# Will this change to a Trainium2 kernel pass its check?

The kernel runs 3 model parts in a row (fastc, vitl, phimoe) on the 8 cores of one Trainium2 chip. It is written with Tile and Bass and kept as a source tree under src/, which a build step joins into one file. The check builds it, runs it in the instruction-level simulator with the race detector on, and compares the outputs with a reference. The source before the change passes.

## The change

~~~diff
--- a/src/schedule.py
+++ b/src/schedule.py
@@ -67,7 +67,7 @@
     stream.start(15, behind=(v.mix_got,))
     own = Own(m, v)
     with opened(m, [h.last_got[:, :, :]], 1, "last") as cc:
-        project(m, v, h)
+        project(m, v, h, own)
         last_to_all(m, h, cc)
     with opened(m, [h.shares[:, :, :]], 1) as cc:
         last_mlp(m, v, h, own)
--- a/src/vitl/last.py
+++ b/src/vitl/last.py
@@ -6,7 +6,6 @@
     nc, pe, act, dve, rows = m.nc, m.pe, m.act, m.dve, slice(LAST, LAST + ROWS)
     with section(m, "vl_last") as done:
         own.begin(done)
-        own.up(12)
         ps = [m.arena.bank(6)[:, ROWS * j : ROWS * j + ROWS] for j in range(4)]
         for j in range(4):
             for k in range(8):
--- a/src/vitl/mlp.py
+++ b/src/vitl/mlp.py
@@ -5,20 +5,21 @@
 class Own:
     def __init__(self, m, v):
         self.m, self.v, self.t, self.piece, self.k = m, v, 0, 0, 0
-    def begin(self, done):
-        self.done, self.banks, self.made, self.used = done, Banks(self.m, (0, 1, 2, 3)), {}, {}
+    def begin(self, done, banks=(0, 1, 2, 3)):
+        self.done, self.banks, self.made, self.used = done, Banks(self.m, banks), {}, {}
     def end(self):
         for tick, tensor in self.used.values():
             self.done.at(tick, tensor)
     def use(self, tick, *tensors):
         for t in tensors:
             self.used[tick[0], id(t)] = tick, t
-    def up(self, n):
+    def up(self, n, hT={}):
         m, v, nc = self.m, self.v, self.m.nc
         for t in range(self.t, self.t + n):
             b, w = self.banks.take(), v.up[t // 8]
             ps = m.arena.bank(b)[:, 0:128]
             for i, k in enumerate(in_turn(8)):
+                m.pe.wait(hT.get(k))
                 last = nc.tensor.matmul(ps, lhsT=w[:, k, t % 8 * 128 : t % 8 * 128 + 128], rhs=v.hT[:, k, :], start=i == 0, stop=i == 7)
             ready = m.pe.did(last)
             m.act.wait(ready)
--- a/src/vitl/project.py
+++ b/src/vitl/project.py
@@ -29,7 +29,7 @@
             last = nc.tensor.matmul(ps, lhsT=v.mixT[:, k, :], rhs=v.wo[:, k, cols], start=False, stop=n == 7)
         v.norm.part(m, 0, c, ps, pe.did(last))
     return x
-def project(m, v, h):
+def project(m, v, h, own):
     nc, pe, act, dve, s = m.nc, m.pe, m.act, m.dve, v.norm
     with section(m, "vl_project") as done:
         turner = Turner(m, done, v.mixT, 128)
@@ -42,15 +42,19 @@
         done.at(pe.now(), s.xn[0])
         done.at(act.now(), s.xn[0], v.shift, *s.own(), m.arena.pairs[2])
         ticks = turner.scaled(v.hT, 8, lambda k: v.cols("g_m", k), lambda k: v.cols("b_m", k))
-        keep_warm(m, 5)
+        done.at(ticks[3], v.cols.cols)
+        done.at(ticks[7], v.cols.cols)
+        keep_warm(m, 2)
         dve.wait(ticks[3], ticks[7])
         sent = dve.did(nc.vector.tensor_copy(out=h.last_send[:, :, :], in_=v.hT[:, :, LAST : LAST + ROWS]))
         done.at(sent, h.last_send)
         for ps, cols in x:
             dve.did(nc.vector.tensor_tensor(v.xb[:, cols], ps, v.b_down[:, cols], ALU.add))
-        done.pe = [m.const.ident, m.const.pick, m.arena.pairs[0]]
-        done.act = [v.mixT, v.cols.cols]
-        done.dve = [v.mixT, v.cols.cols, v.xb, v.b_down, v.shift, *s.own(), *s.xn, *m.arena.pairs[1:3]]
+        own.begin(done, (0, 1, 3))
+        own.up(12, dict(enumerate(ticks)))
+        own.end()
+        done.pe = [m.const.ident, m.const.pick]
+        done.dve = [v.xb, v.b_down, v.shift, *s.own(), *s.xn, *m.arena.pairs[1:3]]
         done.pool = [s.rstd, s.mv, m.const.half]
 def last_to_all(m, h, cc):
     cc.from_core(m, 7, h.last_got[:, :, :], h.last_send[:, :, :])
~~~

## Review

The change moves own.up(12) from the vl_last section into vl_project, with banks 0, 1, 3 and per-k waits on hT ticks, and drops several done entries. What does project in src/vitl/project.py do before and after the moved call, and which banks do x and the turner hold?

~~~text
$ cat -n src/vitl/project.py | sed -n '1,65p'
1	from src.common.consts import add_row
2	from src.common.engines import section
3	from src.common.names import ALU
4	from src.common.norms import Turner, in_turn
5	from src.common.warm import keep_warm
6	from src.phimoe.config import LAST, ROWS
7	from src.vitl.config import EPS, SLOPE
8	def turn_bias(m, v):
9	    nc, dve, b = m.nc, m.dve, v.cols.at["b_up"]
10	    with section(m, "vl_bias") as done:
11	        both = v.cols.cols[:, b : b + 32].unsqueeze(1).to_broadcast([128, 2, 32])
12	        dve.wait(dve.did(nc.vector.tensor_scalar(v.up2[:, :, :], both, SLOPE, None, ALU.mult)))
13	        pid, twice = m.pid_dve, v.up2[:, :, :].rearrange("p a t -> p (a t)")
14	        for t, u, n in ((0, pid, 4), (4, (pid & 6) + ((pid + 1) & 1), 4), (8, (pid & 6) + 2, 24)):
15	            dve.did(nc.vector.tensor_copy(out=v.b_up[:, t : t + n], in_=twice[:, m.ds(u * 4, n)]))
16	        done.dve = [v.cols.cols, v.up2, v.b_up]
17	def add_mix(m, v, turner):
18	    nc, pe = m.nc, m.pe
19	    x = [(m.arena.bank(b)[:, 0:n], slice(c, c + n)) for b, c, n in ((4, 0, 512), (5, 512, 256), (2, 768, 256))]
20	    for ps, cols in x:
21	        add_row(m, ps, v.b_o[:, cols], 0, 128)
22	        y0 = slice(cols.start % 512, (cols.stop - 1) % 512 + 1)
23	        nc.tensor.matmul(ps, lhsT=m.const.ident[:, :], rhs=v.xr[:, y0], start=False, stop=False)
24	    turner.flip(lambda k: v.mix_got[:, k, :], 8)
25	    mixT = turner.plain(v.mixT[:, :, :], 8)
26	    for c, (ps, cols) in enumerate(x):
27	        for n, k in enumerate(in_turn(8)):
28	            pe.wait(mixT[k])
29	            last = nc.tensor.matmul(ps, lhsT=v.mixT[:, k, :], rhs=v.wo[:, k, cols], start=False, stop=n == 7)
30	        v.norm.part(m, 0, c, ps, pe.did(last))
31	    return x
32	def project(m, v, h):
33	    nc, pe, act, dve, s = m.nc, m.pe, m.act, m.dve, v.norm
34	    with section(m, "vl_project") as done:
35	        turner = Turner(m, done, v.mixT, 128)
36	        x = add_mix(m, v, turner)
37	        done.at(pe.now(), v.mix_got, v.b_o, v.xr, v.mixT, v.wo, *m.arena.pairs[1:3])
38	        ready = s.by_both(m, x, EPS, v.shift)
39	        keep_warm(m, 9)
40	        turner.home = v.hT
41	        turner.flip(lambda k: s.xn[0][:, 128 * k : 128 * k + 128], 8, ready)
42	        done.at(pe.now(), s.xn[0])
43	        done.at(act.now(), s.xn[0], v.shift, *s.own(), m.arena.pairs[2])
44	        ticks = turner.scaled(v.hT, 8, lambda k: v.cols("g_m", k), lambda k: v.cols("b_m", k))
45	        keep_warm(m, 5)
46	        dve.wait(ticks[3], ticks[7])
47	        sent = dve.did(nc.vector.tensor_copy(out=h.last_send[:, :, :], in_=v.hT[:, :, LAST : LAST + ROWS]))
48	        done.at(sent, h.last_send)
49	        for ps, cols in x:
50	            dve.did(nc.vector.tensor_tensor(v.xb[:, cols], ps, v.b_down[:, cols], ALU.add))
51	        done.pe = [m.const.ident, m.const.pick, m.arena.pairs[0]]
52	        done.act = [v.mixT, v.cols.cols]
53	        done.dve = [v.mixT, v.cols.cols, v.xb, v.b_down, v.shift, *s.own(), *s.xn, *m.arena.pairs[1:3]]
54	        done.pool = [s.rstd, s.mv, m.const.half]
55	def last_to_all(m, h, cc):
56	    cc.from_core(m, 7, h.last_got[:, :, :], h.last_send[:, :, :])
~~~

The diff shows Own.up only in part. What do the full Own.up and its later users in src/vitl/mlp.py record, wait for and put in done?

~~~text
$ cat -n src/vitl/mlp.py | sed -n '1,80p'
1	from src.common.engines import Banks, section
2	from src.common.names import ACT, ALU
3	from src.common.norms import in_turn
4	from src.vitl.config import PIECES, SLOPE
5	class Own:
6	    def __init__(self, m, v):
7	        self.m, self.v, self.t, self.piece, self.k = m, v, 0, 0, 0
8	    def begin(self, done):
9	        self.done, self.banks, self.made, self.used = done, Banks(self.m, (0, 1, 2, 3)), {}, {}
10	    def end(self):
11	        for tick, tensor in self.used.values():
12	            self.done.at(tick, tensor)
13	    def use(self, tick, *tensors):
14	        for t in tensors:
15	            self.used[tick[0], id(t)] = tick, t
16	    def up(self, n):
17	        m, v, nc = self.m, self.v, self.m.nc
18	        for t in range(self.t, self.t + n):
19	            b, w = self.banks.take(), v.up[t // 8]
20	            ps = m.arena.bank(b)[:, 0:128]
21	            for i, k in enumerate(in_turn(8)):
22	                last = nc.tensor.matmul(ps, lhsT=w[:, k, t % 8 * 128 : t % 8 * 128 + 128], rhs=v.hT[:, k, :], start=i == 0, stop=i == 7)
23	            ready = m.pe.did(last)
24	            m.act.wait(ready)
25	            self.made[t] = m.act.did(nc.scalar.activation(out=v.hid[t // 8][:, t % 8, :], in_=ps, func=ACT.Silu, scale=SLOPE, bias=v.b_up[:, t : t + 1]))
26	            self.banks.give(b, self.made[t])
27	            self.use(ready, w, v.hT, m.arena.pairs[b // 2])
28	            self.use(self.made[t], v.hid[t // 8], v.b_up, m.arena.pairs[b // 2])
29	        self.t += n
30	    def down(self, n):
31	        m, v, nc = self.m, self.v, self.m.nc
32	        for i in range(n):
33	            (first, width, b), k = PIECES[self.piece], self.k
34	            ps, pair = m.arena.bank(b)[:, 0:width], m.arena.pairs[b // 2]
35	            m.pe.wait(self.made.get(k), None if k else self.banks.free.get(b))
36	            last = nc.tensor.matmul(ps, lhsT=v.hid[k // 8][:, k % 8, :], rhs=v.down[k // 8][:, k % 8, first : first + width], start=k == 0, stop=k == 31)
37	            self.k = (k + 1) % 32
38	            if k % 8 == 7 or i == n - 1:
39	                ready = m.pe.did(last)
40	                self.use(ready, v.hid[k // 8], v.down[k // 8], pair)
41	            if k == 31:
42	                m.dve.wait(ready)
43	                y1 = v.y1[self.piece]
44	                made = m.dve.did(nc.vector.scalar_tensor_tensor(y1[:, :], ps, 1 / SLOPE, v.xb[:, first : first + width], ALU.mult, ALU.add))
45	                self.use(made, y1, v.xb, pair)
46	                self.piece += 1
47	def rest(m, v, own, n):
48	    with section(m, "vl_rest") as done:
49	        own.begin(done)
50	        own.down(n)
51	        own.end()
~~~

The helper names section, Turner, Banks, keep_warm and in_turn appear in the diff without their definitions. In which files and lines of src are they defined?

~~~text
$ grep -rnE '(class|def) (section|Turner|Banks|keep_warm|in_turn|opened|Done|Engine|Arena|Norm|Stream|did|wait|now|at|own|part|cols|scaled|pairs|bank)\b' src
src/common/warm.py:8:def keep_warm(m, n, bank=0):
src/common/arena.py:4:class Arena:
src/common/arena.py:10:    def at(self, name, shape, dtype):
src/common/arena.py:22:    def bank(self, i):
src/common/engines.py:5:    def did(self, ins):
src/common/engines.py:9:    def wait(self, *ticks):
src/common/engines.py:17:    def now(self):
src/common/engines.py:19:class Done:
src/common/engines.py:22:    def at(self, tick, *tensors):
src/common/engines.py:26:def section(m, name):
src/common/engines.py:42:class Banks:
src/common/stream.py:17:class Stream:
src/common/exchange.py:47:def opened(m, outs, sends, stream=None):
src/common/norms.py:2:class Norm:
src/common/norms.py:13:    def part(self, m, g, c, x, ready):
src/common/norms.py:47:    def own(self):
src/common/norms.py:49:def in_turn(tiles, alone=False):
src/common/norms.py:52:class Turner:
src/common/norms.py:81:    def scaled(self, out, tiles, gain, bias, func=ACT.Identity, alone=False):
src/fastc/state.py:73:    def cols(self, key, k=0):
~~~

The lines show x on banks 4, 5 and 2, and the moved call would issue Own.up on banks 0, 1 and 3 after the call of scaled. What do did, wait, now, Done.at, section and Banks do in src/common/engines.py?

~~~text
$ cat -n src/common/engines.py | sed -n '1,75p'
1	from contextlib import contextmanager
2	class Line:
3	    def __init__(self, sem, engine):
4	        self.engine, self.sem, self.n, self.seen = engine, sem, 0, {}
5	    def did(self, ins):
6	        ins.then_inc(self.sem, 1)
7	        self.n += 1
8	        return self, self.n
9	    def wait(self, *ticks):
10	        for tick in ticks:
11	            if tick is None:
12	                continue
13	            line, n = tick
14	            if self.seen.get(line, 0) < n:
15	                self.engine.wait_ge(line.sem, n)
16	                self.seen[line] = n
17	    def now(self):
18	        return self, self.n
19	class Done:
20	    def __init__(self):
21	        self.pe, self.act, self.dve, self.pool, self.more = [], [], [], [], {}
22	    def at(self, tick, *tensors):
23	        line, n = tick
24	        self.more.setdefault((line.sem, n), []).extend(tensors)
25	@contextmanager
26	def section(m, name):
27	    lines = {"pe": m.pe, "act": m.act, "dve": m.dve, "pool": m.pool}
28	    for line in lines.values():
29	        line.n, line.seen = 0, {}
30	    done, table = Done(), {}
31	    with m.tc.tile_critical(name=name, done=table):
32	        yield done
33	        for key, line in lines.items():
34	            tensors = getattr(done, key)
35	            assert line.n > 0 or not tensors, (name, key)
36	            if line.n:
37	                table.setdefault((line.sem, line.n), []).extend(whole(t) for t in tensors)
38	        for key, tensors in done.more.items():
39	            table.setdefault(key, []).extend(whole(t) for t in tensors)
40	def whole(t):
41	    return t[(slice(None),) * len(t.shape)]
42	class Banks:
43	    def __init__(self, m, banks):
44	        self.m, self.banks, self.turn, self.free = m, banks, 0, {}
45	    def take(self):
46	        b = self.banks[self.turn % len(self.banks)]
47	        self.turn += 1
48	        self.m.pe.wait(self.free.get(b))
49	        return b
50	    def give(self, b, tick):
51	        self.free[b] = tick
~~~

The grep placed Norm, in_turn and Turner in src/common/norms.py. Which banks, pairs and scratch do Norm and Turner write, and on which engines?

~~~text
$ cat -n src/common/norms.py | sed -n '1,80p'
1	from src.common.names import ACT, ALU, BF16, F32
2	class Norm:
3	    def __init__(self, m, name, rows, groups, width, first=0):
4	        self.rows, self.groups, self.width, self.p = rows, groups, width, slice(first, first + rows)
5	        self.parts = 1 if width <= 512 else 3
6	        at = m.arena.at
7	        self.stats = at(name + "_stats", [128, groups, self.parts, 6], F32)
8	        self.mv = at(name + "_mv", [128, groups, 2], F32)
9	        self.rstd = at(name + "_rstd", [128, groups], F32)
10	        self.xn = [at(f"{name}_xn{g}", [128, width], BF16) for g in range(groups)]
11	    def clear(self, m):
12	        return m.pool.did(m.nc.gpsimd.memset(self.mv[:, :, :], 1.0))
13	    def part(self, m, g, c, x, ready):
14	        m.dve.wait(ready)
15	        self.last = m.dve.did(m.nc.vector.bn_stats(out=self.stats[self.p, g, c, :], in_=x))
16	    def measure(self, m, g, eps):
17	        nc, dve, pool, p = m.nc, m.dve, m.pool, self.p
18	        dve.wait(self.last)
19	        dve.wait(dve.did(nc.vector.bn_aggr(out=self.mv[p, g, :], in_=self.stats[p, g, :, :])))
20	        pool.wait(dve.did(nc.vector.tensor_scalar(self.mv[p, g, 1:2], self.mv[p, g, 1:2], eps, None, ALU.add)))
21	        return pool.did(nc.gpsimd.tensor_tensor(self.rstd[:, g : g + 1], self.mv[:, g, 1:2], m.const.half[:, 0:1], ALU.pow))
22	    def rows_of(self, g):
23	        return self.mv[self.p, g, 0:1], self.rstd[self.p, g : g + 1]
24	    def apply(self, m, g, x, eps, root=None):
25	        m.dve.wait(root or self.measure(m, g, eps))
26	        return m.dve.did(m.nc.vector.tensor_scalar(self.xn[g][self.p, :], x, *self.rows_of(g), ALU.subtract, ALU.mult))
27	    def by_both(self, m, x, eps, shift):
28	        mean, root = self.rows_of(0)
29	        m.dve.wait(self.measure(m, 0, eps))
30	        m.act.wait(m.dve.did(m.nc.vector.scalar_tensor_tensor(shift[self.p, :], mean, -1.0, root, ALU.mult, ALU.mult)))
31	        for ps, cols in x[1:]:
32	            second = m.dve.did(m.nc.vector.tensor_scalar(self.xn[0][self.p, cols], ps, mean, root, ALU.subtract, ALU.mult))
33	        ps, cols = x[0]
34	        first = m.act.did(m.nc.scalar.activation(out=self.xn[0][self.p, cols], in_=ps, func=ACT.Identity, scale=root, bias=shift[self.p, :]))
35	        return first, second
36	    def norm(self, m, g, x, eps, ready):
37	        self.part(m, g, 0, x, ready)
38	        return self.apply(m, g, x, eps)
39	    def norm_both(self, m, made, eps):
40	        x0, t = made[0]()
41	        self.part(m, 0, 0, x0, t)
42	        root = self.measure(m, 0, eps)
43	        x1, t1 = made[1]()
44	        first = self.apply(m, 0, x0, eps, root)
45	        self.part(m, 1, 0, x1, t1)
46	        return [first, self.apply(m, 1, x1, eps)]
47	    def own(self):
48	        return [self.stats, self.mv, self.rstd]
49	def in_turn(tiles, alone=False):
50	    half = tiles // 2
51	    return list(range(tiles)) if alone else [k for j in range(half) for k in (half + j, j)]
52	class Turner:
53	    def __init__(self, m, done, home, rows, p=None):
54	        self.m, self.done, self.home, self.rows, self.p, self.free = m, done, home, rows, p or slice(0, 128), {}
55	        self.pitch = self.p.stop - self.p.start
56	    def flip(self, src, tiles, xn=None, first=6):
57	        m, half, ticks = self.m, tiles // 2, []
58	        for i in range(2):
59	            m.pe.wait(*(xn if xn and isinstance(xn[0], tuple) else (xn,)), self.free.get(first + i))
60	            for j in range(half):
61	                to = m.arena.bank16(first + i)[:, j * self.pitch : (j + 1) * self.pitch]
62	                t = m.nc.tensor.transpose(to, src(i * half + j), m.const.ident[self.p, self.p])
63	            ticks.append(m.pe.did(t))
64	        self.flipped = first, ticks
65	        self.done.at(ticks[1], m.arena.pairs[first // 2])
66	        return self.flipped
67	    def _bank(self, b, half):
68	        return self.m.arena.bank16(b)[:, 0 : half * self.pitch].rearrange("p (k t) -> p k t", t=self.pitch)
69	    def _read(self, b, tick):
70	        self.free[b] = tick
71	        self.done.at(tick, self.m.arena.pairs[b // 2], self.home)
72	    def plain(self, out, tiles, of=None):
73	        m, half, ticks, (first, flipped) = self.m, tiles // 2, [], of or self.flipped
74	        for i, line in enumerate((m.act, m.dve)):
75	            line.wait(flipped[i])
76	            src, dst = self._bank(first + i, half)[:, :, 0 : self.rows], out[:, i * half : (i + 1) * half, :]
77	            t = line.did(m.nc.scalar.copy(out=dst, in_=src) if i == 0 else m.nc.vector.tensor_copy(out=dst, in_=src))
78	            self._read(first + i, t)
79	            ticks += [t] * half
80	        return ticks
~~~

The grep placed Arena in src/common/arena.py. How do pairs and banks map, and where do named tensors of the arena lie?

~~~text
$ cat -n src/common/arena.py | sed -n '1,60p'
1	from src.common.memory import FIXED_AT, PLAN, RING_AT, SLAB, SLOT, verify
2	from src.common.names import BF16, F32
3	BANK = 512
4	class Arena:
5	    def __init__(self, nc):
6	        self.nc, self.sizes = nc, {}
7	        self.base = (nc.sbuf_base + 31) // 32 * 32
8	        self.slab = nc.alloc_sbuf_tensor("slab", [128, SLAB // 4], F32)
9	        self.pairs = [nc.alloc_psum_tensor(f"banks{2 * i}{2 * i + 1}", [128, 2, BANK], F32) for i in range(4)]
10	    def at(self, name, shape, dtype):
11	        size = 4 if dtype == F32 else 2
12	        for n in shape[1:]:
13	            size *= n
14	        self.sizes[name] = size
15	        return self.nc.alloc_sbuf_tensor_at(name, shape, dtype, offset=self.base + PLAN[name][0])
16	    def on(self, name, shape, dtype, offset):
17	        assert RING_AT <= offset < FIXED_AT + SLOT
18	        return self.nc.alloc_sbuf_tensor_at(name, shape, dtype, offset=self.base + offset)
19	    def check(self):
20	        assert self.sizes.keys() == PLAN.keys(), self.sizes.keys() ^ PLAN.keys()
21	        verify(self.sizes)
22	    def bank(self, i):
23	        return self.pairs[i // 2][:, i % 2, :]
24	    def bank16(self, i):
25	        return self.bank(i).bitcast(BF16)
~~~

The diff shows that project now receives own at line 70 of src/schedule.py, inside the opened block of last_got. Which sections and stream starts come before and after project there?

~~~text
$ cat -n src/schedule.py | sed -n '1,80p'
1	from src.common.exchange import in_written_order, on_core_0, opened
2	from src.common.names import BF16, SP
3	from src.common.stream import Stream
4	from src.fastc import attend as fc_attend
5	from src.fastc.conv import conv
6	from src.fastc.config import EPS
7	from src.fastc.ffn import ffn, then_norm
8	from src.fastc.final import rows_plan, second_group, store_rows, then_out, to_next, turn_out
9	from src.fastc.qkv import queries_keys, to_heads, values, values_to_heads
10	from src.fastc.start import Meanwhile, load_small, other_diagonals, start
11	from src.fastc.state import Fastc
12	from src.phimoe import attend as ph_attend
13	from src.phimoe.leave import collect, leave, mix_to_all, y2_of_all
14	from src.phimoe.prepare import prepare, turn_keys
15	from src.phimoe.rows import shares_to_all
16	from src.phimoe.state import Phimoe
17	from src.vitl import attend as vl_attend
18	from src.vitl.config import PIECES
19	from src.vitl.enter import enter
20	from src.vitl.fold import Fold, fold_bias_now
21	from src.vitl.last import last_mlp
22	from src.vitl.mlp import Own, rest
23	from src.vitl.project import last_to_all, project, turn_bias
24	from src.vitl.state import Vitl
25	def fastc(m, f, v, h, stream):
26	    start(m, f, stream)
27	    ffn(m, f, f.xin, "f1", f.f1up, f.f1down, Meanwhile(m, f), then_norm(m, f, EPS), 3)
28	    with opened(m, [f.qT[0:64, :], f.kT[0:64, :]], 2) as cc:
29	        queries_keys(m, f)
30	        cc.send(*to_heads(f))
31	    with opened(m, [f.V[:, :, 0:64]], 3, "values") as cc:
32	        values(m, f)
33	        cc.send(*values_to_heads(f))
34	    other_diagonals(m, f)
35	    stream.start(3, 4, 5, 6, behind=(f.kT, f.V))
36	    with opened(m, [f.mix_got[0:84, :, :]], 1) as cc:
37	        fc_attend.attend(m, f)
38	        cc.send(fc_attend.to_owners(f))
39	    stream.start(8, 9, behind=(f.mix_got,))
40	    load_small(m, f, v, h)
41	    with opened(m, [c[:, :, :, :] for c in v.c_all], 2) as cc:
42	        conv(m, f)
43	        stream.start(10, 11)
44	        ffn(m, f, f.x, "f2", f.f2up, f.f2down, Fold(m, v), then_out(m, f), 5)
45	        turn_out(m, f, 0)
46	        cc.send(to_next(f, v, 0))
47	        second_group(m, f)
48	        fold_bias_now(m, v)
49	        turn_keys(m, h, (0, 1))
50	        turn_out(m, f, 1)
51	        cc.send(to_next(f, v, 1))
52	def vitl(m, f, v, h, stream, y0_all):
53	    turn_bias(m, v)
54	    enter(m, v)
55	    stream.start(12, behind=v.c_all)
56	    plan, outs = rows_plan(f, v, y0_all)
57	    with opened(m, outs, 2, "aside") as cc:
58	        cc.point_to_point(m, plan, outs)
59	    stream.start(7, 13, 14)
60	    v.load_late(m, h)
61	    with opened(m, [v.mix_got[:, :, :]], 1) as cc:
62	        vl_attend.attend(m, v)
63	        cc.send(vl_attend.to_owners(v))
64	    store_rows(m, f, y0_all)
65	    prepare(m, h)
66	    turn_keys(m, h, (2, 3))
67	    stream.start(15, behind=(v.mix_got,))
68	    own = Own(m, v)
69	    with opened(m, [h.last_got[:, :, :]], 1, "last") as cc:
70	        project(m, v, h)
71	        last_to_all(m, h, cc)
72	    with opened(m, [h.shares[:, :, :]], 1) as cc:
73	        last_mlp(m, v, h, own)
74	        cc.send(shares_to_all(h))
75	    stream.start(16, 17, 18, behind=(h.shares,))
76	    return own
77	def phimoe(m, v, h, own):
78	    store = m.nc.sync.dma_start
79	    rows = m.outs[1][:, :].rearrange("(r p) f -> p r f", p=128)
80	    def y1_out(i):
~~~

The earlier lines of Turner ended at plain. What ticks does scaled return for each k, and which engine writes which half of hT?

~~~text
$ cat -n src/common/norms.py | sed -n '80,120p'
80	        return ticks
81	    def scaled(self, out, tiles, gain, bias, func=ACT.Identity, alone=False):
82	        m, half, ticks, (first, flipped) = self.m, tiles // 2, [], self.flipped
83	        for i in range(2):
84	            by_act = i == 0 or alone or func != ACT.Identity
85	            line = m.act if by_act else m.dve
86	            line.wait(flipped[i])
87	            for j in range(half):
88	                k, src = i * half + j, self._bank(first + i, half)[:, j, 0 : self.rows]
89	                if by_act:
90	                    t = m.nc.scalar.activation(out=out[:, k, :], in_=src, func=func, scale=gain(k), bias=bias(k))
91	                else:
92	                    t = m.nc.vector.tensor_scalar(out[:, k, :], src, gain(k), bias(k), ALU.mult, ALU.add)
93	                ticks.append(line.did(t))
94	            self._read(first + i, ticks[-1])
95	        return ticks
~~~

The lines show Own.end re-listing up, hT, hid, b_up and pairs, and Arena.at placing tensors by PLAN. Hazards: hid or b_up sharing bytes with tensors live in vl_project, a lost done entry, the per-k hT waits, banks 0, 1, 3 beside x in bank 2, and weights not yet loaded. The import in src/common/arena.py names src/common/memory.py as the source of PLAN. At which offsets and for which lifetimes are the vitl and last tensors placed there?

~~~text
$ cat -n src/common/memory.py | sed -n '1,80p'
1	STAGES = ("start", "ffn1", "heads", "attend", "conv", "ffn2", "out",
2	          "enter", "vattend", "keys", "project", "mlp",
3	          "pattend", "leave")
4	SLAB = 212_000
5	RING_AT, SLOT, RING = 61_440, 16_384, 8
6	FIXED_AT = RING_AT + RING * SLOT
7	PLAN = {
8	    "ident": (0, "start", "leave"),
9	    "minus": (256, "start", "keys"),
10	    "pick": (512, "start", "project"),
11	    "half": (1856, "start", "pattend"),
12	    "fc_early_rows": (2048, "start", "ffn1"),
13	    "fc_up_rows_f1": (6144, "start", "ffn1"),
14	    "fc_up_rows_f2": (7168, "start", "ffn1"),
15	    "fc_taps_rows": (3072, "start", "heads"),
16	    "fc_rows": (2432, "start", "heads"),
17	    "fc_bias_rows": (4096, "start", "ffn2"),
18	    "fc_angles": (9216, "start", "ffn1"),
19	    "fc_mix_got": (16000, "start", "conv"),
20	    "fc_n_stats": (18048, "start", "out"),
21	    "fc_n_mv": (18112, "start", "out"),
22	    "fc_n_rstd": (18144, "start", "out"),
23	    "fc_n_xn0": (18176, "start", "out"),
24	    "fc_n_xn1": (19200, "start", "out"),
25	    "fc_mask": (32704, "start", "conv"),
26	    "fc_xin0": (32768, "start", "ffn1"),
27	    "fc_xin1": (33792, "start", "ffn1"),
28	    "fc_rinv": (60896, "start", "attend"),
29	    "tops": (210976, "start", "vattend"),
30	    "fc_early_cols": (2304, "ffn1", "ffn1"),
31	    "fc_b_ups_f1": (2880, "ffn1", "ffn1"),
32	    "fc_b_ups_f2": (2944, "ffn1", "ffn2"),
33	    "fc_cols": (2688, "ffn1", "ffn2"),
34	    "fc_taps_cols": (3328, "ffn1", "heads"),
35	    "fc_trig": (8192, "ffn1", "ffn1"),
36	    "fc_x": (9856, "ffn1", "out"),
37	    "fc_hT": (20224, "ffn1", "ffn2"),
38	    "fc_diag": (21568, "ffn1", "conv"),
39	    "fc_trigT": (30784, "ffn1", "heads"),
40	    "fc_rot": (31424, "ffn1", "heads"),
41	    "fc_hid": (34816, "ffn1", "ffn1", "ffn2", "ffn2"),
42	    "fc_wqk": (40960, "ffn1", "heads"),
43	    "fc_qT": (53760, "ffn1", "attend"),
44	    "fc_kT": (56352, "ffn1", "attend"),
45	    "fc_V": (58912, "ffn1", "attend"),
46	    "fc_raw": (13952, "heads", "heads"),
47	    "fc_straight": (35328, "heads", "heads"),
48	    "fc_turned": (36608, "heads", "heads"),
49	    "fc_qk": (49152, "heads", "attend"),
50	    "fc_v0": (51712, "heads", "attend"),
51	    "fc_v1": (52736, "heads", "attend"),
52	    "fc_mix_send": (13952, "attend", "conv"),
53	    "fc_PT0": (32768, "attend", "attend"),
54	    "fc_PT1": (36224, "attend", "attend"),
55	    "fc_rest": (60256, "attend", "attend"),
56	    "fc_part": (60768, "attend", "attend"),
57	    "fc_bc_g_out": (6144, "conv", "out"),
58	    "fc_bc_b_out": (7168, "conv", "out"),
59	    "fc_gate": (32768, "conv", "conv"),
60	    "fc_u": (35456, "conv", "conv"),
61	    "vl_c_all0": (51200, "conv", "enter"),
62	    "vl_c_all1": (56320, "conv", "enter"),
63	    "vl_rows": (208896, "conv", "ffn2"),
64	    "vl_bv": (209984, "conv", "out"),
65	    "vl_gb16": (209408, "conv", "out"),
66	    "ph_rows": (210496, "conv", "keys"),
67	    "ph_flag": (209440, "conv", "mlp"),
68	    "vl_V": (13952, "ffn2", "vattend"),
69	    "vl_b_o": (25600, "ffn2", "project"),
70	    "fc_y00": (40960, "ffn2", "vattend"),
71	    "vl_qT": (43008, "ffn2", "vattend"),
72	    "vl_kT": (47104, "ffn2", "vattend"),
73	    "vl_cols": (209152, "ffn2", "project"),
74	    "vl_gain": (209920, "ffn2", "ffn2"),
75	    "vl_bv2": (210240, "ffn2", "enter"),
76	    "fc_cT0": (16064, "out", "enter"),
77	    "fc_cT1": (16704, "out", "enter"),
78	    "fc_y01": (41984, "out", "vattend"),
79	    "vl_bias": (209952, "out", "enter"),
80	    "vl_c": (2048, "enter", "enter"),
~~~

The import in src/schedule.py names src/vitl/state.py as the home of Vitl. How are up, hid, hT, b_up, mixT, wo, xr and xb placed, and in which slots of the stream?

~~~text
$ cat -n src/vitl/state.py | sed -n '1,80p'
1	from src.common.columns import Columns
2	from src.common.engines import section
3	from src.common.names import BF16, F32
4	from src.common.norms import Norm
5	from src.common.stream import Batch
6	from src.common.memory import RING_AT, SLOT
7	from src.vitl.config import PIECES
8	class Vitl:
9	    def __init__(self, m, stream):
10	        at, i = m.arena.at, m.ins
11	        keys = ["g_m", "b_m", "b_up", "b_q", "b_k"]
12	        self.cols = Columns(m, "vl", [(k, i["vitl_" + k]) for k in keys])
13	        self.gb16 = at("vl_gb16", [128, 2, 8], BF16)
14	        self.gain = at("vl_gain", [128, 8], F32)
15	        self.bias = at("vl_bias", [128, 2], F32)
16	        self.bv = at("vl_bv", [1, 128], BF16)
17	        self.bv2 = at("vl_bv2", [128, 128], BF16)
18	        self.rinv = at("vl_rinv", [128, 4], F32)
19	        self.c_all = [at(f"vl_c_all{j}", [128, 8, 4, 80], BF16) for j in range(2)]
20	        self.c = at("vl_c", [128, 4, 1024], BF16)
21	        self.qT = at("vl_qT", [128, 2, 1024], BF16)
22	        self.kT = at("vl_kT", [128, 2, 1024], BF16)
23	        self.V = at("vl_V", [128, 8, 2, 66], BF16)
24	        self.PT = [at(f"vl_PT{j}", [128, 8, 256], BF16) for j in range(2)]
25	        self.mix_send = at("vl_mix_send", [128, 8, 2, 64], BF16)
26	        self.mix_got = at("vl_mix_got", [128, 8, 128], BF16)
27	        self.mixT = at("vl_mixT", [128, 8, 128], BF16)
28	        self.xr = at("vl_xr", [128, 512], BF16)
29	        self.b_o = at("vl_b_o", [128, 1024], BF16)
30	        self.b_down = at("vl_b_down", [128, 1024], BF16)
31	        self.xb = at("vl_xb", [128, 1024], F32)
32	        self.norm = Norm(m, "vl_n", 128, 1, 1024)
33	        self.shift = at("vl_shift", [128, 1], F32)
34	        self.hT = at("vl_hT", [128, 8, 128], BF16)
35	        self.hid = [at(f"vl_hid{j}", [128, 8, 128], BF16) for j in range(4)]
36	        self.y1 = [at(f"vl_y1{i}", [128, width], BF16) for i, (_, width, _) in enumerate(PIECES)]
37	        self.raw, self.folded = (stream.place(n, 6, b, k, width) for n, b, k, width in (("vl_raw", 0, 24, 128), ("vl_folded", 6144, 4, 384)))
38	        self.low = m.arena.on("vl_low", [128, 384], F32, RING_AT + 6 * SLOT + 9216)
39	        stream.load("vl_raw", 6, self.raw, [(self.raw[:, 8 * j + 4 * h : 8 * j + 4 * h + 4, :], i["vitl_w_" + k][512 * h : 512 * h + 512, :].rearrange("(p k) n -> p k n", k=4))
40	                                            for j, k in enumerate("qkv") for h in range(2)])
41	        self.wo = stream.add("vl_wo", 7, 0, i["vitl_w_o"])
42	        up, down = (i["vitl_w_" + k].rearrange("(k p) n -> p k n", p=128) for k in ("up", "down"))
43	        self.up = [stream.place(f"vl_up{j}", 8 + j, 0, 8, 1024) for j in range(4)]
44	        self.down = [stream.place(f"vl_down{j}", 12 + j, 0, 8, 1024) for j in range(3)] + [at("vl_down3", [128, 8, 1024], BF16)]
45	        for j in range(4):
46	            parts = [(0, m.pid, 4), (4, (m.pid & 6) + ((m.pid + 1) & 1), 4)] if j == 0 else [(0, ((m.pid & 6) + 2 * j) & 6, 8)]
47	            stream.load(f"vl_up{j}", 8 + j, self.up[j], [(self.up[j][:, :, 128 * t : 128 * (t + n)], up[:, :, m.ds(u * 512, 128 * n)]) for t, u, n in parts])
48	            stream.load(f"vl_down{j}", 12 + j, self.down[j], [(self.down[j][:, t : t + n, :], down[:, m.ds(u * 4, n), :]) for t, u, n in parts])
49	        self.up2 = at("vl_up2", [128, 2, 32], F32)
50	        self.b_up = at("vl_b_up", [128, 32], F32)
51	    def load(self, batch, q, ins):
52	        self.cols.load(batch, q)
53	        rows = lambda k, h: ins[f"vitl_{k}_a"][512 * h : 512 * h + 512].rearrange("(p k) -> p k", k=4)
54	        batch.load(q, self.gb16, *[(self.gb16[:, j, 4 * h : 4 * h + 4], rows(k, h)) for j, k in enumerate("gb") for h in range(2)])
55	        batch.load(q, self.bv, (self.bv[:, :], ins["vitl_b_v"].unsqueeze(0)))
56	    def load_late(self, m, h):
57	        q, i = m.nc.sync, m.ins
58	        with section(m, "vl_load_late") as done:
59	            batch = Batch(m, done, "late")
60	            batch.load(q, self.b_o, (self.b_o[0:1, :], i["vitl_b_o"].unsqueeze(0)))
61	            batch.load(q, self.b_down, (self.b_down[:, :], i["vitl_b_down"].unsqueeze(0).to_broadcast([128, 1024])))
62	            h.load_late(batch, q, i)
63	            batch.end()
~~~

Answers: scaled gives one tick per k, act for 0 to 3 and dve for 4 to 7, so dict(enumerate(ticks)) matches k; up[0] and up[1] are in slots 8 and 9. The first part of PLAN stops at vl_c. At which bytes and stages do vl_hid, vl_hT, vl_mixT, vl_xr and last tensors lie?

~~~text
$ cat -n src/common/memory.py | sed -n '80,159p'
80	    "vl_c": (2048, "enter", "enter"),
81	    "vl_rinv": (209536, "enter", "vattend"),
82	    "vl_up2": (12288, "enter", "enter"),
83	    "ph_gb_rows": (27648, "enter", "keys"),
84	    "vl_b_up": (12544, "enter", "pattend"),
85	    "vl_PT0": (2048, "vattend", "vattend"),
86	    "vl_PT1": (6144, "vattend", "vattend"),
87	    "vl_mix_send": (18432, "vattend", "project"),
88	    "vl_mix_got": (20480, "vattend", "mlp"),
89	    "vl_xr": (24576, "enter", "project"),
90	    "vl_b_down": (35840, "vattend", "project"),
91	    "ph_cols": (210752, "keys", "pattend"),
92	    "ph_gb": (210784, "keys", "pattend"),
93	    "ph_own_rows": (211904, "keys", "leave"),
94	    "ident32": (210944, "keys", "pattend"),
95	    "ph_mask": (211456, "keys", "pattend"),
96	    "ph_tiles16": (211520, "keys", "keys"),
97	    "ph_rot": (211648, "keys", "pattend"),
98	    "ph_avg": (14912, "keys", "pattend"),
99	    "ph_ones": (15168, "keys", "pattend"),
100	    "vl_mixT": (22528, "project", "project"),
101	    "vl_xb": (31744, "project", "leave"),
102	    "vl_n_stats": (37888, "project", "project"),
103	    "vl_n_mv": (27648, "project", "project"),
104	    "vl_n_rstd": (27680, "project", "project"),
105	    "vl_shift": (27712, "project", "project"),
106	    "vl_n_xn0": (38016, "project", "project"),
107	    "vl_hT": (40096, "project", "pattend"),
108	    "ph_last_send": (59392, "project", "mlp"),
109	    "vl_down3": (43008, "keys", "leave"),
110	    "ph_last_got": (28672, "project", "mlp"),
111	    "vl_hid0": (2048, "mlp", "leave"),
112	    "vl_hid1": (4096, "mlp", "leave"),
113	    "vl_hid2": (6144, "mlp", "leave"),
114	    "vl_hid3": (8192, "mlp", "leave"),
115	    "ph_last_x": (59904, "mlp", "mlp"),
116	    "ph_last_hid": (60928, "mlp", "mlp"),
117	    "ph_share": (12800, "mlp", "pattend"),
118	    "ph_shares": (22528, "mlp", "pattend"),
119	    "ph_y1T": (29184, "pattend", "leave"),
120	    "vl_y10": (10240, "pattend", "leave"),
121	    "ph_xT": (15680, "pattend", "pattend"),
122	    "ph_c": (15936, "pattend", "pattend"),
123	    "ph_sq": (16448, "pattend", "pattend"),
124	    "ph_diag": (16704, "pattend", "pattend"),
125	    "ph_root": (13312, "keys", "pattend"),
126	    "ph_cn": (16768, "pattend", "pattend"),
127	    "ph_scaled": (17280, "pattend", "pattend"),
128	    "ph_hT": (18304, "pattend", "pattend"),
129	    "ph_raw": (18944, "pattend", "pattend"),
130	    "ph_qk": (19104, "pattend", "pattend"),
131	    "ph_vT": (19264, "pattend", "pattend"),
132	    "ph_v_new": (19296, "pattend", "pattend"),
133	    "ph_sT": (19552, "pattend", "pattend"),
134	    "ph_s_new": (20064, "pattend", "pattend"),
135	    "ph_P": (20128, "pattend", "pattend"),
136	    "ph_Pn": (21216, "pattend", "pattend"),
137	    "ph_PT": (21760, "pattend", "pattend"),
138	    "ph_PT_new": (22016, "pattend", "pattend"),
139	    "ph_stats": (22144, "pattend", "pattend"),
140	    "ph_mix": (22176, "pattend", "leave"),
141	    "ph_mix_all": (26624, "pattend", "leave"),
142	    "vl_y11": (10752, "pattend", "leave"),
143	    "vl_y12": (11264, "leave", "leave"),
144	    "vl_y13": (11776, "leave", "leave"),
145	    "vl_y14": (12032, "leave", "leave"),
146	    "ph_mixT": (13376, "leave", "leave"),
147	    "ph_y2": (14400, "leave", "leave"),
148	    "ph_y2_all": (22528, "leave", "leave"),
149	}
150	def verify(sizes):
151	    index = STAGES.index
152	    spans = [(name, at, at + sizes[name], index(held[i]), index(held[i + 1])) for name, (at, *held) in PLAN.items() for i in range(0, len(held), 2)]
153	    for i, (name, lo, hi, first, last) in enumerate(spans):
154	        assert hi <= RING_AT or lo >= FIXED_AT + SLOT and hi <= SLAB, name
155	        for other, lo2, hi2, first2, last2 in spans[i + 1 :]:
156	            apart = hi <= lo2 or hi2 <= lo or last < first2 or last2 < first
157	            assert apart, f"{name} and {other} want the same bytes at the same time"
~~~

PLAN puts hid0 and hid1 at 2048 and 4096 from stage mlp; PT0 at 2048 ends at vattend. PT0 from 2048 is the tenant that hid0 and hid1 would follow if written in vl_project. In which section of vl attend is PT0 written and read, on which engines, and which ticks close it in done?

~~~text
$ cat -n src/vitl/attend.py | sed -n '1,75p'
1	from src.common.attention import Attention
2	from src.common.engines import section
3	from src.common.exchange import swap
4	from src.common.names import ACT
5	from src.vitl.plan import ORDER
6	def items(m, v):
7	    maxes, rows, exps, mixes = [], [], [], []
8	    for i in range(16):
9	        h, c = i // 8, 128 * (i % 8)
10	        keys = [(512 * j, v.kT[:, h, 512 * j : 512 * j + 512]) for j in range(2)]
11	        maxes.append((v.qT[:, h, c : c + 128], keys, 1024, i, None, None))
12	    for w in range(8):
13	        h, c, PT = w // 4, 256 * (w % 4), v.PT[w % 2]
14	        q = v.qT[:, h, c : c + 256]
15	        rows.append(((2 * w, 2 * w + 1), v.qT[64:65, h, c : c + 256]))
16	        for k in range(0, 8, 2):
17	            pieces = [(256 * a, v.kT[:, h, 128 * (k + a) : 128 * (k + a) + 128], q) for a in range(2)]
18	            exps.append((w, pieces, 512, PT[:, k : k + 2, :].rearrange("p k q -> p (k q)"), w))
19	        for g in range(2):
20	            r = 2 * (w % 4)
21	            pieces = [(PT[:, k, 128 * g : 128 * g + 128], v.V[:, k, h, 0:65]) for k in range(8)]
22	            mixes.append((w, 65 * g, pieces, (128, v.mix_send[:, r : r + 2, h, :], 2) if g else None))
23	    return maxes, rows, exps, mixes
24	def attend(m, v):
25	    with section(m, "vl_attend") as done:
26	        a = Attention(m, 0.125, *items(m, v), v.rinv, m.const.tops)
27	        a.play(ORDER)
28	        done.at(m.act.now(), v.qT, *v.PT, *m.arena.pairs[2:])
29	        m.act.did(m.nc.scalar.activation(out=v.rinv[:, 3:4], in_=m.const.half[:, 0:1], func=ACT.Silu))
30	        done.pe = [v.qT, v.kT, v.V, m.const.tops, m.const.minus, m.const.ident, m.const.pick, *v.PT, *m.arena.pairs]
31	        done.act = [v.rinv, m.const.half]
32	        for p in range(2):
33	            done.at(a.pair_free[p], m.arena.pairs[p])
34	        done.dve = [m.const.tops, v.rinv, v.mix_send, m.arena.pairs[3]]
35	def to_owners(v):
36	    return swap(v.mix_got[:, :, :], v.mix_send[:, :, :, :].rearrange("p s h c -> p s (h c)"), "R p S f -> S p R f")
~~~

PT0 is listed at act and PE ticks in vl_attend. No hazard named earlier was found to fire. Does the check on the changed kernel agree?

## Verdict

1. The change moves the first 12 tiles of Own.up from vl_last into vl_project, on banks 0, 1, 3.
2. hT: the section boundary ordered it before. Now PE waits per k; scaled (norms.py 83-95) returns ticks in k order, act 0-3, DVE 4-7, so the enumeration matches.
3. Bytes: hid0 and hid1 fill 2048 to 6144, planned from stage mlp. In PLAN no tenant of stage project lies there; PT0 ends at vattend, is listed by vl_attend, and PE reads it earlier in its own order.
4. Banks: x keeps 4, 5, 2; flips use 6, 7. Bank 0 follows keep_warm. take waits for the act tick before reuse. Own.end lists pairs 0 and 1 at PE and act ticks, and the final DVE tick still lists pair 1.
5. Dropped entries: mixT is listed by Turner._read and line 37; cols by ticks 3 and 7, its last readers; pair 0 by Own.end.
6. Weights: up[0] and up[1] are slots 8 and 9, started in fastc. Slots 16 to 18 start after vl_last.
7. Order: PE waits only for earlier emitted ticks, so no cycle appears. The last_send copy on DVE is emitted before the up work.
8. The heaviest risk, bytes of hid live early, is closed by PLAN. Later sections begin with empty made and rely on listed ticks.

Forecast: passes.

## The check

~~~text
tile_stack_fastc_vitl_phimoe.py: 39 modules, 2020 lines
Relative error of output 0 in the simulator: 3.701e-03
Relative error of output 1 in the simulator: 4.550e-03
Relative error of output 2 in the simulator: 5.669e-03
1 passed
~~~

## What the pass rests on

The changed kernel passed, with errors of at most 5.669e-03, as answered. The wait of PE per k in Own.up is the new order inside vl_project, where Tile adds none between the body's own instructions. Does removing just that line let the matmuls read hT out of order, and which detector reports it?

The wait in Own.up holds each PE matmul until act (k 0 to 3) or DVE (k 4 to 7) has written its part of hT in the same section. Tile adds no waits between instructions of one body, and the two keep_warm matmuls carry no tick. Without the line, the up matmuls of the first tiles follow keep_warm with no order against the writes of scaled. Bank reuse at the fourth tile waits for act, which comes too late for the first three tiles and never covers DVE's half.

~~~diff
--- a/src/vitl/mlp.py
+++ b/src/vitl/mlp.py
@@ -19,7 +19,6 @@
             b, w = self.banks.take(), v.up[t // 8]
             ps = m.arena.bank(b)[:, 0:128]
             for i, k in enumerate(in_turn(8)):
-                m.pe.wait(hT.get(k))
                 last = nc.tensor.matmul(ps, lhsT=w[:, k, t % 8 * 128 : t % 8 * 128 + 128], rhs=v.hT[:, k, :], start=i == 0, stop=i == 7)
             ready = m.pe.did(last)
             m.act.wait(ready)
~~~

The build succeeds and the run fails with a RaceCondition on vl_hT, between a PE matmul of Own.up and a write of scaled on act or DVE; a report of a bad read of vl_hT is less likely.

~~~text
tile_stack_fastc_vitl_phimoe.py: 39 modules, 2019 lines
E   concourse.bass_interp.WorkerRaceCondition: Worker process crashed during simulation: 1 (exit code 1), 2 (exit code 1), 3 (exit code 1), 4 (exit code 1), 5 (exit code 1), 6 (exit code 1), 7 (exit code 1), 8 (exit code 1)
E   Worker 1 raised bass_rust.RaceCondition: Single-core race (core 0)
E   READ(timed_kernel/vl_hT_197) without proper synchronization with prior op WRITE(timed_kernel/vl_hT_197) which is DVE instruction #276, but this READ is only synchronized with DVE instructions through #275.
E   Prior Instruction I-3787 : DVE TensorScalarPtr wait:S[DMAHW0_88]>=16 out=[dt.bfloat16@timed_kernel/vl_hT_197_set+512:[[1024, 128], [1, 128]]] in=[dt.bfloat16@banks67_set+1024:[[2048, 128], [1, 128]], dt.float32@timed_kernel/vl_cols_170_set+4:[[50, 128], [1, 1]], dt.float32@timed_kernel/vl_cols_170_set+12:[[50, 128], [1, 1]]] op0=AluOpType.mult reverse0=False op1=AluOpType.add reverse1=False apply_transpose=False is_tensor_scalar_addr=False is_scalar_tensor_tensor=False is_tensor_tensor_scan=False negate_second_output=False  update:S[did_dve]++1 layer=timed_kernel
E   Current Instruction I-3799 :  PE Matmult wait:S[DMAHW0_88]>=16 out=[dt.float32@banks01_set:[[1024, 128], [1, 128]]] in=[dt.bfloat16@timed_kernel/vl_hT_197_set+512:[[1024, 128], [1, 128]], dt.bfloat16@timed_kernel/vl_up0_211_set+4096:[[8192, 128], [1, 128]]] start_tensor_calc=True stop_tensor_calc=False tile_size=(128, 128) tile_position=(0, 0)  layer=timed_kernel
E   Prior WRITE AP: PhysicalAccessPattern(ap=[[1024, 128], [1, 128]], offset=512, dtype=dt.bfloat16, dynamic_ap_info=None, memref='timed_kernel/vl_hT_197', memsetref='timed_kernel/vl_hT_197_set', shape_register=None, bass_ap=None)
E   Current READ AP: PhysicalAccessPattern(ap=[[1024, 128], [1, 128]], offset=512, dtype=dt.bfloat16, dynamic_ap_info=None, memref='timed_kernel/vl_hT_197', memsetref='timed_kernel/vl_hT_197_set', shape_register=None, bass_ap=None)
E   Shadow view of prior WRITE:1597
E   Shadow view of current READ:1597
E   Prior Instruction Traceback:
E     File "test_sim_stack_fastc_vitl_phimoe.py", line 1161, in test_tile_stack_fastc_vitl_phimoe
E       _rtest()
E     File "test_sim_stack_fastc_vitl_phimoe.py", line 867, in test_tile_stack_fastc_vitl_phimoe
E       _ret = tile_stack_fastc_vitl_phimoe_kernel(tc, ins, outs)
E     File "src/main.py:12, in tile_stack_fastc_vitl_phimoe_kernel
E       schedule__run(common_machine__Machine(tc, ins, outs))
E     File "src/schedule.py:109, in schedule__run
E       schedule__phimoe(m, v, h, schedule__vitl(m, f, v, h, stream, y0_all))
E     File "src/schedule.py:70, in schedule__vitl
E       vitl_project__project(m, v, h, own)
E     File "src/vitl/project.py:44, in vitl_project__project
E       ticks = turner.scaled(v.hT, 8, lambda k: v.cols("g_m", k), lambda k: v.cols("b_m", k))
E     File "src/common/norms.py:92, in scaled
E       t = m.nc.vector.tensor_scalar(out[:, k, :], src, gain(k), bias(k), common_names__ALU.mult, common_names__ALU.add)
E   Current Instruction Traceback:
E     File "test_sim_stack_fastc_vitl_phimoe.py", line 1161, in test_tile_stack_fastc_vitl_phimoe
E       _rtest()
E     File "test_sim_stack_fastc_vitl_phimoe.py", line 867, in test_tile_stack_fastc_vitl_phimoe
E       _ret = tile_stack_fastc_vitl_phimoe_kernel(tc, ins, outs)
E     File "src/main.py:12, in tile_stack_fastc_vitl_phimoe_kernel
E       schedule__run(common_machine__Machine(tc, ins, outs))
E     File "src/schedule.py:109, in schedule__run
E       schedule__phimoe(m, v, h, schedule__vitl(m, f, v, h, stream, y0_all))
E     File "src/schedule.py:70, in schedule__vitl
E       vitl_project__project(m, v, h, own)
E     File "src/vitl/project.py:54, in vitl_project__project
E       own.up(12, dict(enumerate(ticks)))
E     File "src/vitl/mlp.py:22, in up
E       last = nc.tensor.matmul(ps, lhsT=w[:, k, t % 8 * 128 : t % 8 * 128 + 128], rhs=v.hT[:, k, :], start=i == 0, stop=i == 7)
E   caused by RuntimeError: in instruction I-3799: OpDebugInfo(OpDebugInfoData { op_name: None, tensorizer_id: None, filename: Some("tile_stack_fastc_vitl_phimoe.py"), lineno: Some(1476), bass_funcname: Some("vitl_mlp__Own.up"), kernel_name: Some("test_tile_stack_fastc_vitl_phimoe:timed_kernel"), 
E   (The other workers' errors are in this exception's `raised`, and on stderr.)
1 failed
~~~

## Why

The change moves twelve tiles of Own.up into vl_project, where scaled (src/common/norms.py) writes vl_hT on act for k 0 to 3 and on DVE for k 4 to 7. In src/vitl/mlp.py, PE waits for each k's act or DVE tick before the moved matmul that reads that part. With that line the kernel passed; with it alone removed, worker 1 raised a RaceCondition between the DVE write of vl_hT at offset 512 (k 4) and a matmul of Own.up. The runs do not isolate act's half, the banks, the early hid bytes or the done entries.

In these runs, the matmuls of Own.up in the section that writes hT held with per-k waits and raced without them, while the earlier source ran these tiles in the later section vl_last and passed without such waits.

Read before the verdict: src/vitl/project.py:1-65, src/vitl/mlp.py:1-80, src/common/engines.py:1-75, src/common/norms.py:1-80, src/common/arena.py:1-60, src/schedule.py:1-80, src/common/norms.py:80-120, src/common/memory.py:1-80, src/vitl/state.py:1-80, src/common/memory.py:80-159, src/vitl/attend.py:1-75.
